# Will this change to a Trainium2 kernel pass its check?

The kernel runs 3 model parts in a row (gpt2xl, stablelm, starcoder3) on the 8 cores of one Trainium2 chip. It is written with Tile and Bass and kept as a source tree under src/, which a build step joins into one file. The check builds it, runs it in the instruction-level simulator with the race detector on, and compares the outputs with a reference. The source before the change passes.

## The change

~~~diff
--- a/src/common/down.py
+++ b/src/common/down.py
@@ -2,7 +2,7 @@
 from src.common.context import BF16, F32
 def new_part(cx, width):
     cx.parts += 1
-    return cx.arena.tile("part", [128, width], BF16, cx.parts % 3)
+    return cx.arena.tile("part", [128, width], BF16, cx.parts % 2)
 def partial_rows(cx, part, hid, kt, weights, width, cut):
     for lo in range(0, width, cut):
         acc = cx.arena.bank("acc", [128, cut], F32)
--- a/src/common/stream.py
+++ b/src/common/stream.py
@@ -5,10 +5,11 @@
     def __init__(self, cx):
         self.cx, self.loads = cx, 0
         self.ring = [cx.tc.alloc_semaphore(f"stream{i}") for i in range(RING)]
-    def load(self, tile, pieces, queues=("sync",), after=None):
+    def load(self, tile, pieces, queues=("sync",), after=None, short=False):
         sem = self.ring[self.loads % RING]
         self.loads += 1
-        pieces = [p for piece in pieces for p in short_runs(*piece)]
+        if short:
+            pieces = [p for piece in pieces for p in short_runs(*piece)]
         with self.cx.tc.tile_critical(name=f"load{self.loads}", done={(sem, 16 * len(pieces)): [tile]}):
             if after is not None:
                 self.cx.nc.sync.keepalive_nop([self.cx.nc.sync.lower_ap(after)])
@@ -39,7 +40,7 @@
             pieces = []
             for index, src in sources:
                 pieces += tiled(t[(slice(None), slice(None), *index)], src[128 * lo : min(rows, 128 * hi)], min(rows, 128 * hi) - 128 * lo)
-            cx.stream.load(t, pieces, after=after)
+            cx.stream.load(t, pieces, after=after, short=True)
             self.tiles.append(t)
             self.parts += [t[:, k] for k in range(hi - lo)]
     def __getitem__(self, k):
--- a/src/gpt2xl/config.py
+++ b/src/gpt2xl/config.py
@@ -5,6 +5,7 @@
 LAST_HEAD = 24 * HEAD
 FF_OWN, FF_LOCAL = 768, 256
 TILES = TOKENS // 128
+STEPS = ((0, 1), (2, 3), (4, 5))
 CHUNKS = {"A": (0, 1), "B": (2, 3, 4, 5)}
 EPS = 1e-5
 KT = ktiles(D)
--- a/src/gpt2xl/ln1.py
+++ b/src/gpt2xl/ln1.py
@@ -1,7 +1,6 @@
 from src.common import evac, mm, norms
 from src.common.context import BF16, F32
-from src.gpt2xl.config import CHUNKS, D, EPS, KT, OWN, PIECES, ROW_CHUNKS, TILES, span
-SECOND = (2, 3, 4, 5, "own")
+from src.gpt2xl.config import D, EPS, KT, OWN, PIECES, ROW_CHUNKS, TILES
 def load(cx, st, tiles, queues=("sync",)):
     x = cx.ins["gpt2xl_x"]
     for j in tiles:
@@ -9,7 +8,7 @@
             t = st.x[j] = cx.arena.tile("xo", [96, D], BF16)
             cx.stream.load(t, [(t[OWN * i : OWN * i + OWN], x[cx.own(128 * i, OWN, OWN), :]) for i in range(TILES)], queues)
         else:
-            t = st.x[j] = cx.arena.tile("x", [128, D], BF16, j % 4)
+            t = st.x[j] = cx.arena.tile("x", [128, D], BF16, j)
             cx.stream.load(t, [(t, x[128 * j : 128 * j + 128, :])], queues)
 def start(cx, st):
     st.hT = cx.arena.tile("hT", [128, 13, 768], BF16)
@@ -23,14 +22,14 @@
         n = st.n[j] = cx.arena.tile("no" if j == "own" else "n", list(st.x[j].shape), BF16, 0 if j == "own" else j % 4)
         norms.normalize(cx, n, st.x[j], stats[i], act=i % 2 == 1)
         yield
-def columns(cx, st, name, ring):
+def columns(cx, st, js, ring):
     gain, bias = (lambda k: cx.vec("g_a", k)), (lambda k: cx.vec("b_a", k))
-    if name == "own":
+    if js == "own":
         yield from norms.rows_to_columns(cx, st.hTo, [(st.n["own"], 0)], PIECES, gain, bias, ring)
     else:
-        first, count = span(name)
-        tiles = [(st.n[j], 128 * j - first) for j in CHUNKS[name]]
-        yield from norms.rows_to_columns(cx, st.hT[:, :, first : first + count], tiles, PIECES, gain, bias, ring)
+        first = 128 * js[0]
+        tiles = [(st.n[j], 128 * j - first) for j in js]
+        yield from norms.rows_to_columns(cx, st.hT[:, :, first : first + 128 * len(js)], tiles, PIECES, gain, bias, ring)
 def residual(cx, st):
     st.xbT = cx.arena.tile("xbT", [128, 13, 96], F32)
     for g in (0, 7):
--- a/src/gpt2xl/mlp_down.py
+++ b/src/gpt2xl/mlp_down.py
@@ -17,7 +17,7 @@
     down.sum_in_columns(cx, y, local, boxes, [cx.consts.stack16] * len(js), KT)
     split_rows(lambda a, b, c: nc.vector.tensor_tensor(a, b, c, ALU.add), st.y0T[:, :, own], y, st.xd[:, :, own])
     yield
-    rows = st.rows[name] = cx.arena.tile("y0r", [n, D], BF16, 0 if name == "A" else 1 + js[0] // 2 % 2)
+    rows = st.rows[name] = cx.arena.tile("y0r" if name == "A" else "y0rB", [n, D], BF16, 0 if name == "A" else js[0] // 2 - 1)
     down.columns_to_rows(cx, rows, st.y0T[:, :, own], KT)
     for i, j in enumerate(js):
         box = st.y0[j]
--- a/src/gpt2xl/plan.py
+++ b/src/gpt2xl/plan.py
@@ -5,7 +5,7 @@
 from src.gpt2xl.config import CHUNKS, D, FF_LOCAL, FF_OWN, LAST_HEAD, QKV, own_span, span
 LN2_PHASES = {"A": ("attn", "attn"), "B": ("ob", "mlpA")}
 REGIONS = [
-    Region("x", 3200, "ln1", "qkv", 4), Region("n", 3200, "ln1", "qkv", 4), Region("xo", 3200, "ln1", "qkv"), Region("no", 3200, "ln1", "qkv"),
+    Region("x", 3200, "ln1", "qkv", 6), Region("n", 3200, "ln1", "qkv", 4), Region("xo", 3200, "ln1", "qkv"), Region("no", 3200, "ln1", "qkv"),
     Region("hT", 19968, "ln1", "qkv"), Region("hTo", 2496, "ln1", "qkv"), Region("xbT", 4992, "ln1", "ob"),
     Region("w3", 14976, "ln1", "qkv"), Region("w2", 3328, "ln1", "qkv"), Region("w24", 4992, "ln1", "qkv"), Region("wo", 41600, "ln1", "ob"),
     Region("wup", 19968, "ln1", "mlpB"), Region("wupL", 6656, "ln1", "mlpA"),
@@ -18,15 +18,15 @@
     Region("mask24", 1536, "qkv", "attn"), Region("keys24", 3072, "ln1", "qkv"), Region("tok24", 4, "ln1", "qkv"),
     Region("mixT", 2496, "ln1", "ob"), Region("h2o", 2496, "attn", "mlpA"),
     Region("hidA", 3072, "mlpA", "mlpA"), Region("hidB", 6144, "mlpB", "l3c"), Region("hidL", 384, "attn", "l3c"),
-    Region("part", 4096, "mlpA", "l3c", 3), Region("xd", 4992, "attn", "l3c"),
-    Region("y0T", 2496, "mlpA", "l3c"), Region("y0r", 3200, "mlpA", "l3c", 3),
+    Region("part", 4096, "mlpA", "l3c", 2), Region("xd", 4992, "attn", "l3c"),
+    Region("y0T", 2496, "mlpA", "l3c"), Region("y0r", 3200, "mlpA", "l3c"), Region("y0rB", 3200, "l3b", "l3c", 2),
     Region("bv", 384, "ln1", "qkv"), Region("bkv", 256, "ln1", "qkv"),
     *(Region("ln2" + c + s, n * own_span(c)[1] * 13, *LN2_PHASES[c]) for c in CHUNKS for s, n in (("_x", 4), ("_t", 4), ("_sq", 2))),
     *(Region("ln2" + c + s, 4 * own_span(c)[1], *LN2_PHASES[c]) for c in CHUNKS for s in ("_mean", "_rstd", "_bits")),
 ]
 BOXES = {"kv24": ([96, 8, 128], "ln1", "attn"), "mix": ([128, 8, QKV], "ln1", "ob"), "h2A": ([128, 8, 13, 32], "ln1", "mlpA")}
 MIDDLE_BOXES = {"h2B": ([128, 8, 13, 64], "ob", "mlpB"), **{f"part{j}": ([128, D], "ob", "mlpA") for j in (0, 1)},
-                **{f"y0_{j}": ([128, D], "ob", "l3c") for j in (0, 1)}}
+                "y0_0": ([128, D], "ob", "l3a"), "y0_1": ([128, D], "ob", "l2n")}
 LATE_BOXES = {f"part{j}": ([128, D], "l3a", "l3c") for j in range(2, 6)}
 PUSHES, MIDDLE_PUSHES, LATE_PUSHES = 1 + 6 + 1, 1 + 2 + 2, 8
 def early_vectors(cx):
--- a/src/gpt2xl/qkv.py
+++ b/src/gpt2xl/qkv.py
@@ -1,6 +1,6 @@
 from src.common import evac, mm
 from src.common.context import ALU, BF16, F32
-from src.gpt2xl.config import CHUNKS, KP, QKV, span
+from src.gpt2xl.config import KP, QKV
 def start(cx, st):
     nc = cx.nc
     st.q01, st.q2, *st.k = (cx.arena.tile("qk", [128, 768], BF16, i) for i in range(5))
@@ -15,8 +15,8 @@
     yield
 def scaled(cx, out, in_, bias):
     cx.nc.vector.tensor_scalar(out, in_, bias, 0.125, ALU.add, ALU.mult)
-def chunk(cx, st, name):
-    first, count = span(name)
+def chunk(cx, st, js):
+    first, count = 128 * js[0], 128 * len(js)
     cols, w, v = slice(first, first + count), st.w3, cx.vec
     lhs = {"q01": lambda k: w[k][:, 0, 0:128], "k01": lambda k: w[k][:, 1, 0:128], "q2": lambda k: st.w2[:, k, :]}
     for m, at in lhs.items():
@@ -31,7 +31,7 @@
             scaled(cx, st.q2[0:64, cols], acc[0:64], v("q2")[0:64])
             evac.shift(cx, st.k[2][0:64, cols], acc[64:128], v("q2")[64:128], act=True)
         yield
-    for j in CHUNKS[name]:
+    for j in js:
         acc = cx.arena.bank("acc", [128, QKV], F32)
         mm.accumulate(cx, acc, [(st.hT[:, k, 128 * j : 128 * j + 128], w[k][:, 2, :]) for k, _ in KP])
         cx.nc.vector.tensor_tensor(st.v[:, j, :], acc, st.bv, ALU.add)
--- a/src/schedule.py
+++ b/src/schedule.py
@@ -7,11 +7,11 @@
 from src.common.stream import Stream
 from src.common.weave import by_hand, chain, run as run_stages, weave
 from src.gpt2xl import attention, head24, ln1, ln2, mlp_down, mlp_up, oproj, plan, qkv
-from src.gpt2xl.config import D
+from src.gpt2xl.config import D, STEPS
 from src.stablelm import down as down2, gate_up, norm as norm2, output as output2, plan as plan2
 from src.stablelm.config import D as D2
 from src.starcoder3 import cache, mix, norm as norm3, oproj as oproj3, plan as plan3, qkv as qkv3, scores
-PHASES = ["ln1", "qkv", "attn", "ob", "mlpA", "mlpB", "l2a", "l2b", "l3a", "l3b", "l3c"]
+PHASES = ["ln1", "qkv", "attn", "ob", "mlpA", "mlpB", "l2n", "l2a", "l2b", "l3a", "l3b", "l3c"]
 RINGS = {"acc": [(0, 1), (1, 1)], "tr": [(2, 1)], "mix": [(3, 1)], "wide": [(4, 2), (6, 2)], "half": [(4, 1), (6, 1)],
          "quad": [(4, 1), (5, 1), (6, 1), (7, 1)], "triple": [(4, 3)], "pair": [(0, 2)]}
 BOXES2 = plan2.BOXES | plan3.EARLY_BOXES
@@ -32,13 +32,18 @@
         layers(cx)
 def layers(cx):
     nc = cx.nc
-    st, st2, st3 = SimpleNamespace(x={}, x2={}, hid={}, sums={}, mix={}, rows={}), SimpleNamespace(wgu=[]), SimpleNamespace()
+    st, st2, st3 = SimpleNamespace(x={}, x2={}, hid={}, sums={}, mix={}, rows={}), SimpleNamespace(wgu=[], parts=[]), SimpleNamespace()
     ln1.load(cx, st, (0, 1))
     cx.consts, cx.vec = Consts(cx), Vectors()
     vectors = [cx.vec.load(cx, "vec0", plan.early_vectors(cx), "scalar")]
     plan.small_loads(cx, st)
     plan.qkv_loads(cx, st)
-    ln1.load(cx, st, (2, 3))
+    ln1.load(cx, st, (2, 3, 4, 5))
+    ln1.load(cx, st, ("own",), ("scalar",))
+    vectors += [cx.vec.load(cx, f"vec{i + 1}", v(cx), "scalar") for i, v in enumerate((plan.late_vectors, plan2.vectors, plan3.vectors))]
+    plan.last_head_loads(cx, st)
+    plan.o_loads(cx, st)
+    plan.up_loads(cx, st)
     ln1.start(cx, st)
     cx.ex = Exchange(cx)
     cx.ex.open(tiles(cx, plan.BOXES), plan.PUSHES)
@@ -46,25 +51,7 @@
     oproj.start(cx, st)
     head24.start(cx, st)
     with by_hand(cx):
-        run_stages(ln1.statistics(cx, st, (0, 1), 0))
-        cx.vec.turn(cx, vectors[0])
-        ln1.load(cx, st, (4, 5, "own"))
-        plan.last_head_loads(cx, st)
-        vectors += [cx.vec.load(cx, f"vec{i + 1}", v(cx), "sync") for i, v in enumerate((plan.late_vectors, plan2.vectors, plan3.vectors))]
-        plan.o_loads(cx, st)
-        plan.up_loads(cx, st)
-        run_stages(ln1.columns(cx, st, "A", "quad"), qkv.third_head(cx, st))
-        second = ln1.statistics(cx, st, ln1.SECOND, 2)
-        weave(qkv.chunk(cx, st, "A"), second)
-        weave(chain(ln1.columns(cx, st, "B", "acc"), ln1.columns(cx, st, "own", "acc")), attention.tiles(cx, st, (0, 1)))
-        weave(qkv.chunk(cx, st, "B"), chain(head24.project(cx, st), ln1.residual(cx, st)))
-        for v in vectors[1:]:
-            cx.vec.turn(cx, v)
-        plan.down_loads(cx, st)
-        ln2.start(cx, st)
-        mlp_up.start(cx, st)
-        weave(attention.tiles(cx, st, (2, 3, 4, 5)), chain(head24.attend(cx, st), oproj.chunk(cx, st, "A"), ln2.chunk(cx, st, "A")))
-        run_stages(mlp_up.local(cx, st, "A"))
+        first_half(cx, st, st2, st3, vectors)
         gathered = nc.dram_tensor("y0_gathered", [4, 128, D], BF16)
         gathered1 = nc.dram_tensor("y1_gathered", [2, 128, D2], BF16)
         cx.ex.open(tiles(cx, plan.MIDDLE_BOXES), plan.MIDDLE_PUSHES)
@@ -77,22 +64,45 @@
         weave(mlp_up.chunk(cx, st, "B"), mlp_down.finish(cx, st, "A", (0, 1)))
         plan2.gate_up_loads(cx, st2, (2, 3), after=st.y0[1])
         plan2.down_loads(cx, st2)
-        plan3.qkv_loads(cx, st3)
+        plan3.query_loads(cx, st3)
         cx.ex.open(tiles(cx, BOXES2), plan2.PUSHES + plan3.EARLY_PUSHES)
         run_stages(norm2.run(cx, st2, st.y0), gate_up.run(cx, st2))
-        plan3.value_loads(cx, st3)
+        plan3.key_loads(cx, st3)
         qkv3.rotation(cx, st3)
         cache.start(cx, st3)
         run_stages(down2.run(cx, st2, ("spec16", "spec8")))
-        run_stages(cache.run(cx, st3))
+        plan3.value_loads(cx, st3, after=cx.ex.boxes["spec8"])
         plan3.o_loads(cx, st3)
         cx.ex.open(tiles(cx, BOXES3) | {"y0_rest": gathered[:], "y1_gathered": gathered1[:]}, plan.LATE_PUSHES + plan2.LATE_PUSHES + plan3.PUSHES)
-        weave(chain(norm3.run(cx, st3, st.y0[0]), qkv3.run(cx, st3)), mlp_down.tile(cx, st, "B", 2))
-        weave(chain(norm3.residual(cx, st3), scores.queries(cx, st3), scores.new_keys(cx, st3), scores.run(cx, st3)), mlp_down.tile(cx, st, "B", 3))
-        weave(mix.run(cx, st3), chain(mlp_down.finish(cx, st, "B", (2, 3)), mlp_down.tile(cx, st, "B", 4)))
-        weave(chain(mix.columns(cx, st3), oproj3.run(cx, st3)), chain(mlp_down.tile(cx, st, "B", 5), output2.run(cx, st2, st.rows["A"])))
-        run_stages(mlp_down.finish(cx, st, "B", (4, 5)))
+        third_layer(cx, st, st2, st3)
     cx.ex.close()
+def first_half(cx, st, st2, st3, vectors):
+    a, b, c = STEPS
+    run_stages(ln1.statistics(cx, st, a, 0))
+    cx.vec.turn(cx, vectors[0])
+    run_stages(ln1.columns(cx, st, a, "quad"), qkv.third_head(cx, st))
+    weave(qkv.chunk(cx, st, a), ln1.statistics(cx, st, b, 2))
+    run_stages(ln1.columns(cx, st, b, "acc"))
+    weave(qkv.chunk(cx, st, b), (attention.tiles(cx, st, a), 2), ln1.statistics(cx, st, c, 4))
+    run_stages(ln1.columns(cx, st, c, "acc"))
+    weave(qkv.chunk(cx, st, c), (attention.tiles(cx, st, b), 2), ln1.statistics(cx, st, ("own",), 6))
+    plan.down_loads(cx, st)
+    plan3.key_value_loads(cx, st3)
+    for v in vectors[1:]:
+        cx.vec.turn(cx, v)
+    ln2.start(cx, st)
+    mlp_up.start(cx, st)
+    head = chain(ln1.columns(cx, st, "own", "acc"), head24.project(cx, st), ln1.residual(cx, st), head24.attend(cx, st))
+    weave(attention.tiles(cx, st, c), (chain(head, oproj.chunk(cx, st, "A"), ln2.chunk(cx, st, "A")), 2))
+    run_stages(mlp_up.local(cx, st, "A"))
+def third_layer(cx, st, st2, st3):
+    weave(norm3.run(cx, st3, st.y0[0]), cache.run(cx, st3))
+    weave(qkv3.run(cx, st3), mlp_down.tile(cx, st, "B", 2))
+    weave(chain(norm3.residual(cx, st3), scores.queries(cx, st3), scores.new_keys(cx, st3), scores.run(cx, st3)),
+          chain(output2.run(cx, st2, st.rows["A"]), mlp_down.tile(cx, st, "B", 3)))
+    weave(mix.run(cx, st3), chain(mlp_down.finish(cx, st, "B", (2, 3)), mlp_down.tile(cx, st, "B", 4)))
+    weave(chain(mix.columns(cx, st3), oproj3.run(cx, st3)), mlp_down.tile(cx, st, "B", 5))
+    run_stages(mlp_down.finish(cx, st, "B", (4, 5)))
 def tiles(cx, boxes):
     return {n: cx.arena.tile("box_" + n, s, BF16) for n, (s, _, _) in boxes.items()}
 def shape_bytes(shape):
--- a/src/stablelm/config.py
+++ b/src/stablelm/config.py
@@ -11,4 +11,6 @@
     if m < 12:
         return [(128 * m, 128, 0)]
     return [(1536, 64, 0), (0, 64, 64)] if m == 12 else [(128 * m - Y0, 128, 0)]
+GATE, TAIL, UP = 0, FF_OWN, FF_OWN + 64
+WIDTH = UP + FF_OWN
 
--- a/src/stablelm/gate_up.py
+++ b/src/stablelm/gate_up.py
@@ -1,17 +1,19 @@
 from src.common import mm
 from src.common.context import ACT, ALU, BF16, F32
-from src.stablelm.config import FF_OWN, TOKENS
+from src.stablelm.config import FF_OWN, GATE, TAIL, TOKENS, UP
 def run(cx, st):
     nc = cx.nc
     st.hid = cx.arena.tile("hid2", [128, 6, 256], BF16)
     nc.gpsimd.memset(st.hid[:, :, TOKENS:], 0.0)
+    for t in st.parts:
+        nc.vector.tensor_copy(t[:, :, TAIL : TAIL + 64], t[:, :, UP + FF_OWN - 64 :])
     project = lambda out, col: mm.accumulate(cx, out, [(st.wgu[k][:, col : col + 128], st.hT[:, k, :]) for k in range(16)])
     for m in range(6):
         both = m < 5
         acc = cx.arena.bank("acc", [128, 2, TOKENS], F32)
-        project(acc[:, 0], 128 * m)
+        project(acc[:, 0], GATE + 128 * m)
         if both:
-            project(acc[:, 1], FF_OWN + 64 + 128 * m)
+            project(acc[:, 1], UP + 128 * m)
         rows = slice(0, 128 if both else 64)
         up = acc[:, 1] if both else acc[64:128, 0]
         act = cx.arena.tile("silu", [128, TOKENS], F32, m % 2)
--- a/src/stablelm/plan.py
+++ b/src/stablelm/plan.py
@@ -1,33 +1,31 @@
 from src.common.arena import Region
 from src.common.context import BF16
 from src.common.stream import Weights, tiled
-from src.stablelm.config import D, FF_OWN, Y0
+from src.stablelm.config import D, FF_OWN, GATE, UP, WIDTH, Y0
 EIGHT = ("core_a", "core_b", "hbm")
 SHARDS = {"stablelm_w_gate": (None, EIGHT), "stablelm_w_up": (None, EIGHT), "stablelm_w_down": (EIGHT, None)}
 REGIONS = [
-    Region("wgu", 16 * 1408 * 2, "mlpA", "l2a"), Region("wdn2", 6 * D * 2, "mlpA", "l2b"),
-    Region("n2", 3200, "l2a", "l2a", 2), Region("h2T", 16 * 192 * 2, "l2a", "l2a"),
+    Region("wgu", 16 * WIDTH * 2, "mlpA", "l2a"), Region("wdn2", 6 * D * 2, "mlpA", "l2b"),
+    Region("n2", 3200, "l2n", "l2n", 2), Region("h2T", 16 * 192 * 2, "l2n", "l2a"),
     Region("silu", 768, "l2a", "l2a", 2), Region("hid2", 6 * 256 * 2, "l2a", "l2b"),
-    Region("y1T", 1024, "l3c", "l3c"), Region("y1r", 4096, "l3c", "l3c"),
+    Region("y1T", 1024, "l3b", "l3c"), Region("y1r", 4096, "l3b", "l3c"),
 ]
-BOXES = {"d2_0": ([128, D], "l2a", "l3c"), "d2_1": ([128, D], "l2a", "l3c")}
+BOXES = {"d2_0": ([128, D], "l2n", "l3c"), "d2_1": ([128, D], "l2n", "l3c")}
 PUSHES, LATE_PUSHES = 2, 2
 def vectors(cx):
     return [(n + "2", [(0, 0, v[:Y0]), (25, 0, v[Y0 + 384 :]), (26, 0, v[Y0 : Y0 + 384])]) for n in "gb" for v in [cx.ins[f"stablelm_{n}_m"]]]
 def gate_up_loads(cx, st, parts, after=None):
-    ins, half, row_bytes = cx.ins, FF_OWN, 2 * 2 * FF_OWN
-    columns = [("w_gate", 0, half, 0), ("w_up", half - 64, half, half), ("w_up", 0, half - 64, half + 64)]
     for lo, hi in ((4 * p, 4 * p + 4) for p in parts):
-        t = cx.arena.tile("wgu", [128, hi - lo, 2 * half], BF16, at=lo * row_bytes)
+        t = cx.arena.tile("wgu", [128, hi - lo, WIDTH], BF16, at=lo * WIDTH * 2)
         pieces = []
-        for name, a, b, at in columns:
-            w, out = ins["stablelm_" + name], slice(at, at + b - a)
+        for name, at in (("w_gate", GATE), ("w_up", UP)):
+            w, out = cx.ins["stablelm_" + name], slice(at, at + FF_OWN)
             if lo < 12:
-                pieces += tiled(t[:, :, out], w[128 * lo : 128 * hi, a:b], 128 * (hi - lo))
+                pieces += tiled(t[:, :, out], w[128 * lo : 128 * hi], 128 * (hi - lo))
             else:
-                pieces += [(t[0:64, 0, out], w[1536:Y0, a:b]), (t[64:128, 0, out], w[Y0 + 384 :, a:b])]
-                pieces += tiled(t[:, 1:4, out], w[Y0 : Y0 + 384, a:b], 384)
-        cx.stream.load(t, pieces, after=after)
+                pieces += [(t[0:64, 0, out], w[1536:Y0]), (t[64:128, 0, out], w[Y0 + 384 :])] + tiled(t[:, 1:4, out], w[Y0 : Y0 + 384], 384)
+        cx.stream.load(t, pieces, after=after, short=True)
+        st.parts.append(t)
         st.wgu += [t[:, k] for k in range(hi - lo)]
 def down_loads(cx, st):
     st.wdn = Weights(cx, "wdn2", [D], [((), cx.ins["stablelm_w_down"][:, :])], FF_OWN, (3,), pad=False)
--- a/src/starcoder3/cache.py
+++ b/src/starcoder3/cache.py
@@ -1,13 +1,11 @@
 from src.common import evac, mm
 from src.common.context import BF16
-from src.starcoder3.plan import cache_pieces
-from src.starcoder3.config import BLOCKS, HEAD, KEYS, PAIRS, PAST
+from src.starcoder3.config import BLOCKS, KEYS, PAIRS, PAST
 def start(cx, st):
     st.kT = cx.arena.tile("kT3", [128, PAIRS, KEYS], BF16)
 def run(cx, st):
     for i in range(PAIRS):
-        k = cx.arena.tile("kn", [128, BLOCKS, HEAD], BF16, i % 2)
-        cx.stream.load(k, cache_pieces(k, cx.ins["starcoder3_k_past"], i))
+        k = st.kn[i]
         turned = cx.arena.bank("wide", [128, BLOCKS, 128], BF16)
         for b in range(BLOCKS):
             mm.transpose(cx, turned[:, b, :], k[:, b, :])
--- a/src/starcoder3/plan.py
+++ b/src/starcoder3/plan.py
@@ -7,9 +7,9 @@
     "w_q": (None, EIGHT), "b_q": (EIGHT,), "w_k": (None, EIGHT), "b_k": (EIGHT,), "w_v": (None, EIGHT), "b_v": (EIGHT,),
     "k_past": (EIGHT, None, None, None), "v_past": (EIGHT, None, None, None), "w_o": (None, EIGHT), "b_o": (EIGHT,)}.items()}
 REGIONS = [
-    Region("wq3", 24 * OWN_COLS * 2, "l2a", "l3a"), Region("wkv3", 24 * 64 * 2, "l2a", "l3a"), Region("wo3", 24 * OWN_COLS * 2, "l3a", "l3c"),
-    Region("kn", BLOCKS * 128 * 2, "l2b", "l2b", 2), Region("kT3", PAIRS * KEYS * 2, "l2b", "l3b"), Region("v3", BLOCKS * 128 * 2, "l2b", "l3c", PAIRS),
-    Region("rot", 256, "l2b", "l3b"), Region("sgn", 4, "l2b", "l2b"), Region("bo3", OWN_COLS * 2, "l2b", "l3b"),
+    Region("wq3", 24 * OWN_COLS * 2, "l2n", "l3a"), Region("wkv3", 24 * 64 * 2, "attn", "l3a"), Region("wo3", 24 * OWN_COLS * 2, "l3a", "l3c"),
+    Region("kn", BLOCKS * 128 * 2, "l2b", "l3a", 6), Region("kT3", PAIRS * KEYS * 2, "l2b", "l3b"), Region("v3", BLOCKS * 128 * 2, "l2b", "l3c", PAIRS),
+    Region("rot", 256, "l2b", "l3b"), Region("sgn", 4, "l2b", "l3a"), Region("bo3", OWN_COLS * 2, "l2b", "l3b"),
     Region("x3T", 768, "l3a", "l3b"), Region("h3T", 1152, "l3a", "l3a"), Region("x3r", D * 2, "l3b", "l3b"), Region("x3o", OWN_COLS * 4, "l3b", "l3c"),
     *(Region("ln3" + n, size, "l3a", "l3a") for n, size in (("_c", 1536), ("_sq", 768), ("_t", 1536), ("_mean", 96), ("_rstd", 96), ("_bits", 96))),
     Region("q3T", 3 * TOKENS * 2, "l3a", "l3a"), Region("kv3T", TOKENS * 2, "l3a", "l3a"), Region("q3r", 448 * 2, "l3a", "l3b"),
@@ -17,7 +17,7 @@
     Region("p3", KEYS * 2, "l3b", "l3c", 2), Region("pt3", BLOCKS * 128 * 2, "l3c", "l3c", 2), Region("ptl", 256, "l3c", "l3c", 2),
     Region("mix3", 144, "l3c", "l3c"), Region("mix3r", OWN_COLS * 2, "l3c", "l3c"), Region("m3T", 24 * TOKENS * 2, "l3c", "l3c"), Region("y2o", OWN_COLS * 2, "l3c", "l3c"),
 ]
-EARLY_BOXES = {"spec16": ([128, Y1], "l2a", "l3a"), "spec8": ([64, Y1], "l2a", "l3a")}
+EARLY_BOXES = {"spec16": ([128, Y1], "l2n", "l3a"), "spec8": ([64, Y1], "l2n", "l3a")}
 BOXES = {"q3": ([24, OWN_COLS], "l3a", "l3b"), "kv3": ([1, 3, 2, 8, 32], "l3a", "l3c"), "m3": ([24, 8, OWN_COLS], "l3a", "l3c"),
          "y2": ([24, 8, OWN_COLS], "l3a", "l3c")}
 EARLY_PUSHES, PUSHES = 2, 2 + 1 + 1
@@ -25,17 +25,22 @@
     v = {k[11:]: a for k, a in cx.ins.items() if k.startswith("starcoder3_")}
     return [("g3", [(0, 0, v["g_a"])]), ("b3", [(0, 0, v["b_a"])]), ("bq3", [(0, 0, v["b_q"])]), ("bkv3", [(0, 0, v["b_k"]), (0, 32, v["b_v"])]),
             *((n, [(0, 0, v[n][0]), (1, 0, v[n][0])]) for n in ("cos", "sin"))]
-def qkv_loads(cx, st):
+def query_loads(cx, st):
+    st.wq = Weights(cx, "wq3", [OWN_COLS], [((), cx.ins["starcoder3_w_q"][:, :])], D, (12,))
+def key_value_loads(cx, st):
     ins = cx.ins
-    st.wq = Weights(cx, "wq3", [OWN_COLS], [((), ins["starcoder3_w_q"][:, :])], D, (12,))
     st.wkv = Weights(cx, "wkv3", [2, 32], [((i,), ins["starcoder3_" + n][:, :]) for i, n in enumerate(("w_k", "w_v"))], D)
 def cache_pieces(dst, cache, i):
     src = cache[i // 2, i % 2].rearrange("(p b) e -> p b e", b=BLOCKS)
     return [(dst[:, a:b], src[:, a:b]) for a, b in ((0, 4), (4, 8), (8, 11))]
-def value_loads(cx, st):
+def key_loads(cx, st):
+    st.kn = [cx.arena.tile("kn", [128, BLOCKS, HEAD], BF16, i) for i in range(PAIRS)]
+    for i, k in enumerate(st.kn):
+        cx.stream.load(k, cache_pieces(k, cx.ins["starcoder3_k_past"], i))
+def value_loads(cx, st, after):
     st.v = [cx.arena.tile("v3", [128, BLOCKS, HEAD], BF16, i) for i in range(PAIRS)]
     for i in range(PAIRS):
-        cx.stream.load(st.v[i], cache_pieces(st.v[i], cx.ins["starcoder3_v_past"], i))
+        cx.stream.load(st.v[i], cache_pieces(st.v[i], cx.ins["starcoder3_v_past"], i), after=after if i == 0 else None)
     st.bo = cx.arena.tile("bo3", [TOKENS, OWN_COLS], BF16)
     cx.stream.load(st.bo, [(st.bo, cx.ins["starcoder3_b_o"][:].partition_broadcast(TOKENS))])
 def o_loads(cx, st):
~~~

## Review

The change moves loads, boxes and arena regions, and adds phase l2n between mlpB and l2a. How does arena.py place regions by phase?

~~~text
$ cat -n src/common/arena.py | sed -n '1,80p'
1	import random
2	from dataclasses import dataclass
3	PARTITION_BYTES = 212_480
4	BANK_BYTES = 2048
5	@dataclass(frozen=True)
6	class Region:
7	    name: str
8	    bytes: int
9	    first: str
10	    last: str
11	    slots: int = 1
12	    @property
13	    def span(self):
14	        return -(-self.bytes // 32) * 32 * self.slots
15	def place(regions, live, rank):
16	    placed, offsets, top = [], {}, 0
17	    for r in sorted(regions, key=rank):
18	        a, b = live[r.name]
19	        at = 0
20	        for lo, hi, first, last in placed:
21	            if first <= b and a <= last and lo < at + r.span:
22	                at = max(at, hi)
23	        offsets[r.name] = at
24	        top = max(top, at + r.span)
25	        placed.append((at, at + r.span, a, b))
26	        placed.sort()
27	    return offsets, top
28	def fit(regions, phases, tries=400):
29	    live = {r.name: (phases.index(r.first), phases.index(r.last)) for r in regions}
30	    best = None
31	    for seed in range(tries):
32	        shake = random.Random(seed)
33	        weight = {r.name: r.span * (1 + (seed > 0) * shake.uniform(-0.6, 0.6)) for r in regions}
34	        offsets, top = place(regions, live, lambda r: (-weight[r.name], r.name))
35	        if best is None or top < best[1]:
36	            best = offsets, top
37	        if top <= PARTITION_BYTES:
38	            return best
39	    raise AssertionError(f"SBUF plan needs {best[1]} bytes per partition")
40	class Arena:
41	    def __init__(self, tc, stack, regions, phases, rings):
42	        self.regions = {r.name: r for r in regions}
43	        self.offsets, self.top = fit(regions, phases)
44	        self.sbuf = stack.enter_context(tc.sbuf_pool(name="arena", bufs=1))
45	        self.psum = stack.enter_context(tc.psum_pool(name="banks", bufs=1))
46	        self.rings, self.turn, self.made = rings, dict.fromkeys(rings, 0), 0
47	    def tile(self, name, shape, dtype, slot=0, at=0):
48	        r = self.regions[name]
49	        size = dtype_bytes(dtype)
50	        for n in shape[1:]:
51	            size *= n
52	        assert at + size <= r.bytes and slot < r.slots, (name, shape, at + size, r.bytes)
53	        self.made += 1
54	        where = self.offsets[name] + slot * (r.span // r.slots) + at
55	        return self.sbuf.tile(list(shape), dtype, offset=where, name=f"{name}_{self.made}", tag=f"{name}_{self.made}")
56	    def bank(self, ring, shape, dtype):
57	        runs = self.rings[ring]
58	        first, count = runs[self.turn[ring] % len(runs)]
59	        self.turn[ring] += 1
60	        size = dtype_bytes(dtype)
61	        for n in shape[1:]:
62	            size *= n
63	        assert size <= count * BANK_BYTES, (ring, shape)
64	        self.made += 1
65	        return self.psum.tile(list(shape), dtype, offset=first * BANK_BYTES, name=f"{ring}_{self.made}", tag=f"{ring}_{self.made}")
66	def dtype_bytes(dtype):
67	    return 4 if "32" in str(dtype) else 2
~~~

arena.py lines 15 to 39 place regions from their sizes and declared phases, and line 55 makes each tile at a fixed offset with its own tag; nothing there compares a tile's actual use with those phases. What is the present order of stages in schedule.py?

~~~text
$ cat -n src/schedule.py | sed -n '1,80p'
1	from contextlib import ExitStack
2	from types import SimpleNamespace
3	from src.common.arena import Arena, Region
4	from src.common.consts import Consts, Vectors
5	from src.common.context import BF16, Context
6	from src.common.exchange import Exchange
7	from src.common.stream import Stream
8	from src.common.weave import by_hand, chain, run as run_stages, weave
9	from src.gpt2xl import attention, head24, ln1, ln2, mlp_down, mlp_up, oproj, plan, qkv
10	from src.gpt2xl.config import D
11	from src.stablelm import down as down2, gate_up, norm as norm2, output as output2, plan as plan2
12	from src.stablelm.config import D as D2
13	from src.starcoder3 import cache, mix, norm as norm3, oproj as oproj3, plan as plan3, qkv as qkv3, scores
14	PHASES = ["ln1", "qkv", "attn", "ob", "mlpA", "mlpB", "l2a", "l2b", "l3a", "l3b", "l3c"]
15	RINGS = {"acc": [(0, 1), (1, 1)], "tr": [(2, 1)], "mix": [(3, 1)], "wide": [(4, 2), (6, 2)], "half": [(4, 1), (6, 1)],
16	         "quad": [(4, 1), (5, 1), (6, 1), (7, 1)], "triple": [(4, 3)], "pair": [(0, 2)]}
17	BOXES2 = plan2.BOXES | plan3.EARLY_BOXES
18	BOXES3 = plan.LATE_BOXES | plan3.BOXES
19	ALL_BOXES = plan.BOXES | plan.MIDDLE_BOXES | BOXES2 | BOXES3
20	COMMON = [
21	    Region("ones", 256, "ln1", "l3c"), Region("ident", 256, "ln1", "l3c"), Region("causal", 256, "ln1", "attn"),
22	    Region("stack16", 32, "ln1", "l3c"), Region("stack8", 32, "ln1", "l3c"), *(Region(f"vec{i}", 256, "ln1", "l3c") for i in range(4)), *(Region(f"vec{i}_rows", 128, "ln1", "qkv") for i in range(4)),
23	    Region("ln_stats", 120, "ln1", "l2a", 7), *(Region("ln_" + n, 64, "ln1", "l2a", 7) for n in ("mv", "rstd", "bits", "var", "low")),
24	]
25	def run(tc, ins, outs):
26	    cx = Context(tc, ins, outs)
27	    cx.core, cx.parts, cx.lows = tc.nc.partition_id(), 0, 0
28	    with ExitStack() as stack:
29	        boxes = [Region("box_" + n, shape_bytes(s), a, b) for n, (s, a, b) in ALL_BOXES.items()]
30	        cx.arena = Arena(tc, stack, COMMON + plan.REGIONS + plan2.REGIONS + plan3.REGIONS + boxes, PHASES, RINGS)
31	        cx.stream = Stream(cx)
32	        layers(cx)
33	def layers(cx):
34	    nc = cx.nc
35	    st, st2, st3 = SimpleNamespace(x={}, x2={}, hid={}, sums={}, mix={}, rows={}), SimpleNamespace(wgu=[]), SimpleNamespace()
36	    ln1.load(cx, st, (0, 1))
37	    cx.consts, cx.vec = Consts(cx), Vectors()
38	    vectors = [cx.vec.load(cx, "vec0", plan.early_vectors(cx), "scalar")]
39	    plan.small_loads(cx, st)
40	    plan.qkv_loads(cx, st)
41	    ln1.load(cx, st, (2, 3))
42	    ln1.start(cx, st)
43	    cx.ex = Exchange(cx)
44	    cx.ex.open(tiles(cx, plan.BOXES), plan.PUSHES)
45	    qkv.start(cx, st)
46	    oproj.start(cx, st)
47	    head24.start(cx, st)
48	    with by_hand(cx):
49	        run_stages(ln1.statistics(cx, st, (0, 1), 0))
50	        cx.vec.turn(cx, vectors[0])
51	        ln1.load(cx, st, (4, 5, "own"))
52	        plan.last_head_loads(cx, st)
53	        vectors += [cx.vec.load(cx, f"vec{i + 1}", v(cx), "sync") for i, v in enumerate((plan.late_vectors, plan2.vectors, plan3.vectors))]
54	        plan.o_loads(cx, st)
55	        plan.up_loads(cx, st)
56	        run_stages(ln1.columns(cx, st, "A", "quad"), qkv.third_head(cx, st))
57	        second = ln1.statistics(cx, st, ln1.SECOND, 2)
58	        weave(qkv.chunk(cx, st, "A"), second)
59	        weave(chain(ln1.columns(cx, st, "B", "acc"), ln1.columns(cx, st, "own", "acc")), attention.tiles(cx, st, (0, 1)))
60	        weave(qkv.chunk(cx, st, "B"), chain(head24.project(cx, st), ln1.residual(cx, st)))
61	        for v in vectors[1:]:
62	            cx.vec.turn(cx, v)
63	        plan.down_loads(cx, st)
64	        ln2.start(cx, st)
65	        mlp_up.start(cx, st)
66	        weave(attention.tiles(cx, st, (2, 3, 4, 5)), chain(head24.attend(cx, st), oproj.chunk(cx, st, "A"), ln2.chunk(cx, st, "A")))
67	        run_stages(mlp_up.local(cx, st, "A"))
68	        gathered = nc.dram_tensor("y0_gathered", [4, 128, D], BF16)
69	        gathered1 = nc.dram_tensor("y1_gathered", [2, 128, D2], BF16)
70	        cx.ex.open(tiles(cx, plan.MIDDLE_BOXES), plan.MIDDLE_PUSHES)
71	        st.y0 = {j: cx.ex.boxes[f"y0_{j}"] if j < 2 else gathered[j - 2] for j in range(6)}
72	        run_stages(oproj.chunk(cx, st, "B"))
73	        plan2.gate_up_loads(cx, st2, (0, 1))
74	        weave(mlp_up.chunk(cx, st, "A"), (ln2.chunk(cx, st, "B"), 2))
75	        st.y0T = cx.arena.tile("y0T", [128, 13, 96], BF16)
76	        run_stages(mlp_down.tile(cx, st, "A", 0), mlp_down.tile(cx, st, "A", 1), mlp_up.local(cx, st, "B"))
77	        weave(mlp_up.chunk(cx, st, "B"), mlp_down.finish(cx, st, "A", (0, 1)))
78	        plan2.gate_up_loads(cx, st2, (2, 3), after=st.y0[1])
79	        plan2.down_loads(cx, st2)
80	        plan3.qkv_loads(cx, st3)
~~~

schedule.py line 60 has head24.project before the line 63 down_loads; the change puts plan.down_loads, key_value_loads, ln2.start and mlp_up.start first. Which regions, such as hTo, no and w24, end at qkv, and which start at attn?

~~~text
$ cat -n src/gpt2xl/plan.py | sed -n '1,66p'
1	import numpy as np
2	from src.common.arena import Region
3	from src.common.context import BF16, F32
4	from src.common.stream import Weights
5	from src.gpt2xl.config import CHUNKS, D, FF_LOCAL, FF_OWN, LAST_HEAD, QKV, own_span, span
6	LN2_PHASES = {"A": ("attn", "attn"), "B": ("ob", "mlpA")}
7	REGIONS = [
8	    Region("x", 3200, "ln1", "qkv", 4), Region("n", 3200, "ln1", "qkv", 4), Region("xo", 3200, "ln1", "qkv"), Region("no", 3200, "ln1", "qkv"),
9	    Region("hT", 19968, "ln1", "qkv"), Region("hTo", 2496, "ln1", "qkv"), Region("xbT", 4992, "ln1", "ob"),
10	    Region("w3", 14976, "ln1", "qkv"), Region("w2", 3328, "ln1", "qkv"), Region("w24", 4992, "ln1", "qkv"), Region("wo", 41600, "ln1", "ob"),
11	    Region("wup", 19968, "ln1", "mlpB"), Region("wupL", 6656, "ln1", "mlpA"),
12	    Region("wdn", 19200, "attn", "l3c"), Region("wdnL", 6400, "attn", "l3c"),
13	    Region("qk", 1536, "ln1", "attn", 5), Region("v", 2304, "ln1", "attn"),
14	    Region("p", 1536, "qkv", "attn", 3), Region("pt", 1536, "qkv", "attn", 3), Region("mixr", 384, "qkv", "attn", 2),
15	    Region("small", 32, "ln1", "l3c", 9),
16	    Region("p24", 1536, "attn", "attn"), Region("pt24", 1536, "attn", "attn"),
17	    Region("kvr", 256, "qkv", "attn"), Region("q24", 192, "ln1", "attn"), Region("k24", 1536, "ln1", "attn"),
18	    Region("mask24", 1536, "qkv", "attn"), Region("keys24", 3072, "ln1", "qkv"), Region("tok24", 4, "ln1", "qkv"),
19	    Region("mixT", 2496, "ln1", "ob"), Region("h2o", 2496, "attn", "mlpA"),
20	    Region("hidA", 3072, "mlpA", "mlpA"), Region("hidB", 6144, "mlpB", "l3c"), Region("hidL", 384, "attn", "l3c"),
21	    Region("part", 4096, "mlpA", "l3c", 3), Region("xd", 4992, "attn", "l3c"),
22	    Region("y0T", 2496, "mlpA", "l3c"), Region("y0r", 3200, "mlpA", "l3c", 3),
23	    Region("bv", 384, "ln1", "qkv"), Region("bkv", 256, "ln1", "qkv"),
24	    *(Region("ln2" + c + s, n * own_span(c)[1] * 13, *LN2_PHASES[c]) for c in CHUNKS for s, n in (("_x", 4), ("_t", 4), ("_sq", 2))),
25	    *(Region("ln2" + c + s, 4 * own_span(c)[1], *LN2_PHASES[c]) for c in CHUNKS for s in ("_mean", "_rstd", "_bits")),
26	]
27	BOXES = {"kv24": ([96, 8, 128], "ln1", "attn"), "mix": ([128, 8, QKV], "ln1", "ob"), "h2A": ([128, 8, 13, 32], "ln1", "mlpA")}
28	MIDDLE_BOXES = {"h2B": ([128, 8, 13, 64], "ob", "mlpB"), **{f"part{j}": ([128, D], "ob", "mlpA") for j in (0, 1)},
29	                **{f"y0_{j}": ([128, D], "ob", "l3c") for j in (0, 1)}}
30	LATE_BOXES = {f"part{j}": ([128, D], "l3a", "l3c") for j in range(2, 6)}
31	PUSHES, MIDDLE_PUSHES, LATE_PUSHES = 1 + 6 + 1, 1 + 2 + 2, 8
32	def early_vectors(cx):
33	    v = {k[7:]: a for k, a in cx.ins.items() if k.startswith("gpt2xl_")}
34	    q, k = v["b_q"], v["b_k"]
35	    return [("g_a", [(0, 0, v["g_a"])]), ("b_a", [(0, 0, v["b_a"])]), ("q01", [(0, 0, q[cx.own(0, QKV, 128)])]), ("k01", [(0, 0, k[cx.own(0, QKV, 128)])]),
36	            ("q2", [(0, 0, q[cx.own(128, QKV, 64)]), (1, 0, k[cx.own(128, QKV, 64)])]), ("q24", [(0, 0, q[LAST_HEAD:])]), ("b_o", [(0, 0, v["b_o"])])]
37	def late_vectors(cx):
38	    v = {k[7:]: a for k, a in cx.ins.items() if k.startswith("gpt2xl_")}
39	    return [*((n, [(0, 0, v[n])]) for n in ("g_m", "b_m", "b_down")), ("b_up", [(0, 0, v["b_up"][cx.own(0, FF_OWN, FF_OWN)])]),
40	            ("b_upL", [(0, 0, v["b_up"][8 * FF_OWN :])])]
41	def small_loads(cx, st):
42	    ins, load = cx.ins, cx.stream.load
43	    st.bv = cx.arena.tile("bv", [128, QKV], BF16)
44	    load(st.bv, [(st.bv, ins["gpt2xl_b_v"][cx.own(0, QKV, QKV)].partition_broadcast(128))], ("scalar",))
45	    st.bkv = cx.arena.tile("bkv", [96, 2, 64], BF16)
46	    load(st.bkv, [(st.bkv[:, i], ins["gpt2xl_" + n][LAST_HEAD:].partition_broadcast(96)) for i, n in enumerate(("b_k", "b_v"))], ("scalar",))
47	    numbers = np.array([[128 * j + 16 * c + a for j in range(6) for a in range(16)] for c in range(8)], np.float32)
48	    table = cx.nc.inline_tensor(numbers, "own_tokens")
49	    st.tok24 = cx.arena.tile("tok24", [96, 1], F32)
50	    load(st.tok24, [(st.tok24, table[cx.own(0, 1, 1), :].rearrange("o p -> p o"))], ("scalar",))
51	def qkv_loads(cx, st):
52	    names, ins = ("w_q", "w_k", "w_v"), cx.ins
53	    st.w3 = Weights(cx, "w3", [3, QKV], [((i,), ins["gpt2xl_" + n][:, cx.own(0, QKV, QKV)]) for i, n in enumerate(names)], D, (6,))
54	def last_head_loads(cx, st):
55	    names, ins = ("w_q", "w_k", "w_v"), cx.ins
56	    st.w24 = Weights(cx, "w24", [3, 64], [((i,), ins["gpt2xl_" + n][:, LAST_HEAD:]) for i, n in enumerate(names)], D)
57	def o_loads(cx, st):
58	    st.wo = Weights(cx, "wo", [D], [((), cx.ins["gpt2xl_w_o"])], D, (3, 6, 9))
59	def up_loads(cx, st):
60	    up = cx.ins["gpt2xl_w_up"]
61	    st.wup = Weights(cx, "wup", [FF_OWN], [((), up[:, cx.own(0, FF_OWN, FF_OWN)])], D, (6,))
62	    st.wupL = Weights(cx, "wupL", [FF_LOCAL], [((), up[:, 8 * FF_OWN :])], D)
63	def down_loads(cx, st):
64	    down = cx.ins["gpt2xl_w_down"]
65	    st.wdn = Weights(cx, "wdn", [D], [((), down[cx.own(0, FF_OWN, FF_OWN), :])], FF_OWN, (3,))
66	    st.wdnL = Weights(cx, "wdnL", [D], [((), down[8 * FF_OWN :, :])], FF_LOCAL)
~~~

The head24 stage now follows allocations that belong to phase attn. Which tiles does head24 allocate and read in project and attend?

~~~text
$ cat -n src/gpt2xl/head24.py | sed -n '1,53p'
1	from src.common import evac, mm, softmax
2	from src.common.consts import MASKED
3	from src.common.context import ALU, BF16, F32
4	from src.gpt2xl import qkv
5	from src.gpt2xl.config import KP
6	def start(cx, st):
7	    st.q24 = cx.arena.tile("q24", [128, 96], BF16)
8	    cx.nc.gpsimd.memset(st.q24[64:128], 0.0)
9	    st.k24 = cx.arena.tile("k24", [128, 768], BF16)
10	    cx.nc.gpsimd.memset(st.k24[64:128], 0.0)
11	    st.keys24 = cx.arena.tile("keys24", [96, 768], F32)
12	    cx.nc.gpsimd.iota(st.keys24, [[16, 8], [128, 6], [1, 16]], base=0, channel_multiplier=0, allow_small_or_imprecise_dtypes=True)
13	def project(cx, st):
14	    w = st.w24
15	    acc = cx.arena.bank("acc", [96, 2, 64], F32)
16	    mm.accumulate(cx, acc, [(st.hTo[:, k, :], w[k][:, 1:3, :]) for k, _ in KP])
17	    rows = cx.arena.tile("kvr", [96, 2, 64], BF16)
18	    cx.nc.vector.tensor_tensor(rows, acc, st.bkv, ALU.add)
19	    cx.ex.gather_side(cx.ex.boxes["kv24"], rows.rearrange("p i c -> p (i c)"))
20	    acc = cx.arena.bank("acc", [64, 96], F32)
21	    mm.accumulate(cx, acc, [(w[k][:, 0, :], st.hTo[:, k, :]) for k, _ in KP])
22	    qkv.scaled(cx, st.q24[0:64], acc, cx.vec("q24")[0:64])
23	    st.mask24 = cx.arena.tile("mask24", [96, 768], BF16)
24	    cx.nc.vector.tensor_scalar(st.mask24, st.keys24, st.tok24, MASKED, ALU.is_gt, ALU.mult)
25	    yield
26	def attend(cx, st):
27	    nc, ident, kv = cx.nc, cx.consts.ident, cx.ex.boxes["kv24"]
28	    keys = st.k24
29	    turned = cx.arena.bank("tr", [64, 8, 96], BF16)
30	    for r in range(8):
31	        mm.transpose(cx, turned[:, r, :], kv[:, r, 0:64])
32	    evac.copy(cx, keys[0:64], turned.rearrange("e r t -> e (r t)"))
33	    yield
34	    s = cx.arena.bank("pair", [96, 768], F32)
35	    for lo, hi in ((0, 512), (512, 768)):
36	        nc.tensor.matmul(s[:, lo:hi], st.q24, keys[:, lo:hi], start=True, stop=False)
37	        nc.tensor.matmul(s[:, lo:hi], ident[:96, :96], st.mask24[:, lo:hi], start=False, stop=True)
38	    p = cx.arena.tile("p24", [96, 768], BF16)
39	    sums, low = (cx.arena.tile("small", [96, 1], F32, i) for i in (7, 8))
40	    softmax.exponentials(cx, p, sums, s, 1.0, low)
41	    nc.vector.reciprocal(sums, sums)
42	    nc.vector.tensor_scalar_mul(p, p, sums)
43	    yield
44	    pt = cx.arena.tile("pt24", [96, 8, 96], BF16)
45	    turned = cx.arena.bank("tr", [96, 8, 96], BF16)
46	    for r in range(8):
47	        mm.transpose(cx, turned[:, r, :], p[:, 96 * r : 96 * r + 96])
48	    evac.copy(cx, pt, turned)
49	    yield
50	    mix = cx.arena.bank("acc", [64, 96], F32)
51	    mm.accumulate(cx, mix, [(kv[:, r, 64:128], pt[:, r, :]) for r in range(8)])
52	    evac.copy(cx, st.mixT[0:64, 12, :], mix)
53	    yield
~~~

Regions no, hTo, w24, keys24, tok24, xo and bkv end at qkv (plan.py lines 8 to 23), while head24 lines 16, 21 and 24 read four of them; wdn, wdnL, xd, h2o start at attn. What does the library do with a pool tile made at a fixed offset over one that is still in use: wait, refuse, or fault?

~~~text
$ grep -rnE 'overlap|offset=|released|deadlock|evict' docs
(library or docs, not printed)
~~~

docs 02-tile.md lines 48 to 65 cover offset tiles. What does that page promise when an older tile is read after a newer overlapping tile was written?

~~~text
$ cat -n docs/trainium-docs/programming-models/02-tile.md | sed -n '44,70p'
(library or docs, not printed)
~~~

Page 02-tile.md line 48 says that, for tiles placed by offset, Tile holds a tile's first write back until the last use of any earlier-written tile on the same bytes is over, so a late read of hTo should hold back a newer write on its bytes. Which engines write ln2.start tiles?

~~~text
$ cat -n src/gpt2xl/ln2.py | sed -n '1,18p'
1	from src.common import norms
2	from src.common.context import ALU, BF16, F32
3	from src.gpt2xl.config import D, EPS, KT, own_span
4	def start(cx, st):
5	    st.xd = cx.arena.tile("xd", [128, 13, 96], F32)
6	    st.h2o = cx.arena.tile("h2o", [128, 13 * 96], BF16)
7	def own(st, name):
8	    o, n = own_span(name)
9	    return st.h2o[:, 13 * o : 13 * (o + n)].rearrange("p (k c) -> p k c", k=13)
10	def chunk(cx, st, name):
11	    o, n = own_span(name)
12	    x = st.x2[name]
13	    b = cx.vec("b_down", 0, 13).unsqueeze(2).to_broadcast([128, 13, n])
14	    cx.nc.vector.tensor_tensor(st.xd[:, :, o : o + n], x, b, ALU.add)
15	    tiles = [(k, r) for k, _, r in KT]
16	    yield from norms.columns(cx, own(st, name), x, x, tiles, D, EPS, cx.vec("g_m", 0, 13), cx.vec("b_m", 0, 13), "ln2" + name)
17	    cx.ex.gather_side(cx.ex.boxes["h2" + name].rearrange("p r k c -> p r (k c)"), st.h2o[:, 13 * o : 13 * (o + n)])
18	    yield
~~~

In ln2.py, start only makes the tiles xd and h2o and writes neither. Does mlp_up.start write a tile before head24 reads the older tiles?

~~~text
$ cat -n src/gpt2xl/mlp_up.py | sed -n '1,24p'
1	from src.common import mm
2	from src.common.context import ACT, BF16, F32
3	from src.gpt2xl import ln2
4	from src.gpt2xl.config import KP, OWN, own_span, span
5	def start(cx, st):
6	    st.hidL = cx.arena.tile("hidL", [128, 2, 96], BF16)
7	def chunk(cx, st, name):
8	    count, n = span(name)[1], own_span(name)[1]
9	    box = cx.ex.boxes["h2" + name]
10	    st.hid[name] = cx.arena.tile("hid" + name, [128, 6, count], BF16)
11	    for m in range(6):
12	        acc = cx.arena.bank("acc", [128, 8, n], F32)
13	        mm.accumulate(cx, acc, [(st.wup[k][:, 128 * m : 128 * m + 128], box[:, :, k, :]) for k, _ in KP])
14	        out = st.hid[name][:, m, :].rearrange("p (j r a) -> p r j a", r=8, a=OWN)
15	        cx.nc.scalar.activation(out, acc.rearrange("p r (j a) -> p r j a", a=OWN), ACT.Gelu_apprx_tanh, bias=cx.vec("b_up", m))
16	        yield
17	def local(cx, st, name):
18	    o, n = own_span(name)
19	    h = ln2.own(st, name)
20	    for m in range(2):
21	        acc = cx.arena.bank("acc", [128, n], F32)
22	        mm.accumulate(cx, acc, [(st.wupL[k][:, 128 * m : 128 * m + 128], h[:, k, :]) for k, _ in KP])
23	        cx.nc.scalar.activation(st.hidL[:, m, o : o + n], acc, ACT.Gelu_apprx_tanh, bias=cx.vec("b_upL", m))
24	        yield
~~~

Start of ln2 and mlp_up writes nothing; xd is written in ln2.chunk, which follows head in the chain, so those do not cross hTo readers. How does down.py take part tiles, now that two slots remain?

~~~text
$ cat -n src/common/down.py | sed -n '1,27p'
1	from src.common import evac, mm
2	from src.common.context import BF16, F32
3	def new_part(cx, width):
4	    cx.parts += 1
5	    return cx.arena.tile("part", [128, width], BF16, cx.parts % 3)
6	def partial_rows(cx, part, hid, kt, weights, width, cut):
7	    for lo in range(0, width, cut):
8	        acc = cx.arena.bank("acc", [128, cut], F32)
9	        mm.accumulate(cx, acc, [(hid(k, r), weights[k][:r, lo : lo + cut]) for k, _, r in kt])
10	        evac.copy(cx, part[:, lo : lo + cut], acc)
11	        yield
12	def sum_in_columns(cx, out, first, boxes, stacks, columns):
13	    nc = cx.nc
14	    for m, col, n in columns:
15	        for i, (lhsT, rhs, rows) in enumerate(first(m)):
16	            nc.tensor.matmul(out[rows, m, :], lhsT, rhs, start=i == 0 or rows.start > 0, stop=True, skip_group_check=True)
17	        for i, ((box, at), stack) in enumerate(zip(boxes, stacks)):
18	            cols = slice(at, at + stack.shape[1])
19	            nc.tensor.matmul(out[:n, m, cols], box[:, col : col + n], stack, start=False, stop=True, skip_group_check=True)
20	def columns_to_rows(cx, out, x, columns):
21	    n = x.shape[2]
22	    turned = cx.arena.bank("wide", [n, out.shape[1]], BF16)
23	    for m, col, rows in columns:
24	        mm.transpose(cx, turned[:, col : col + rows], x[:rows, m, :])
25	    half = out.shape[1] // 2
26	    evac.copy(cx, out[:, :half], turned[:, :half], act=True)
27	    evac.copy(cx, out[:, half:], turned[:, half:], act=False)
~~~

When does mlp_down take a part and push it?

~~~text
$ cat -n src/gpt2xl/mlp_down.py | sed -n '1,26p'
1	from src.common import down
2	from src.common.context import ALU, BF16, F32, ktiles
3	from src.gpt2xl.config import CHUNKS, D, DOWN_CUT, FF_OWN, KT, OWN, own_span
4	from src.gpt2xl.oproj import split_rows
5	def tile(cx, st, name, j):
6	    at = 128 * (j - CHUNKS[name][0])
7	    hid = st.hid[name]
8	    part = down.new_part(cx, D)
9	    yield from down.partial_rows(cx, part, lambda k, r: hid[:r, k, at : at + 128], ktiles(FF_OWN), st.wdn, D, DOWN_CUT)
10	    cx.ex.scatter_rows(cx.ex.boxes[f"part{j}"], part)
11	def finish(cx, st, name, js):
12	    nc, o, n = cx.nc, OWN * js[0], OWN * len(js)
13	    own = slice(o, o + n)
14	    y = cx.arena.bank("acc" if n <= 32 else "wide", [128, 13, n], F32)
15	    local = lambda m: [(st.wdnL[i][:, 128 * m : 128 * m + w], st.hidL[:, i, own], slice(0, w)) for i in range(2) for w in [KT[m][2]]]
16	    boxes = [(cx.ex.boxes[f"part{j}"], OWN * i) for i, j in enumerate(js)]
17	    down.sum_in_columns(cx, y, local, boxes, [cx.consts.stack16] * len(js), KT)
18	    split_rows(lambda a, b, c: nc.vector.tensor_tensor(a, b, c, ALU.add), st.y0T[:, :, own], y, st.xd[:, :, own])
19	    yield
20	    rows = st.rows[name] = cx.arena.tile("y0r", [n, D], BF16, 0 if name == "A" else 1 + js[0] // 2 % 2)
21	    down.columns_to_rows(cx, rows, st.y0T[:, :, own], KT)
22	    for i, j in enumerate(js):
23	        box = st.y0[j]
24	        cx.ex.gather_rows(box, rows[OWN * i : OWN * i + OWN])
25	        cx.nc.sync.dma_start(cx.outs[0][128 * j : 128 * j + 128, :], box)
26	    yield
~~~

Does the second layer's down take parts of its own?

~~~text
$ cat -n src/stablelm/down.py | sed -n '1,11p'
1	from src.common import down
2	from src.common.context import BF16
3	from src.stablelm.config import D, DOWN_CUT, KT_HID
4	def run(cx, st, boxes):
5	    for j in (0, 1):
6	        part = down.new_part(cx, D)
7	        yield from down.partial_rows(cx, part, lambda k, r: st.hid[:r, k, 128 * j : 128 * j + 128], KT_HID, st.wdn, D, DOWN_CUT)
8	        if j == 0:
9	            for name, rows in zip(boxes, (slice(1, 33, 2), slice(33, 49, 2))):
10	                cx.ex.gather_rows(cx.ex.boxes[name], part[rows, :])
11	        cx.ex.scatter_rows(cx.ex.boxes[f"d2_{j}"], part)
~~~

Box y0_1 now ends at l2n. What does the second layer's norm read from y0 in the new phase l2n?

~~~text
$ cat -n src/stablelm/norm.py | sed -n '1,14p'
1	from src.common import norms
2	from src.common.context import BF16
3	from src.stablelm.config import EPS, PIECES, REPEATS, ROW_CHUNKS, TOKENS, Y0
4	def run(cx, st, y0):
5	    tiles = []
6	    x = [y0[0], y0[1][:64]]
7	    stats = yield from norms.row_stats(cx, x, ROW_CHUNKS, EPS, 0)
8	    for j, s in enumerate(stats):
9	        n = cx.arena.tile("n2", [x[j].shape[0], Y0], BF16, j)
10	        norms.normalize(cx, n, x[j], s, act=j == 1)
11	        tiles.append((n, 128 * j))
12	    yield
13	    st.hT = cx.arena.tile("h2T", [128, 16, TOKENS], BF16)
14	    yield from norms.rows_to_columns(cx, st.hT, tiles, PIECES, lambda k: cx.vec("g2", k), lambda k: cx.vec("b2", k), "quad", REPEATS)
~~~

Does the changed kernel build and match the reference?

## Verdict

1. The change moves phases, boxes, loads and stages, cuts part to two slots and pads wgu.
2. Phase hazard: hTo, w24 and keys24 end at qkv, but head now reads them after down_loads and key_value_loads are emitted. By 02-tile.md line 48 the newer first write waits for the older last use.
3. ln2.start and mlp_up.start write nothing; xd is written in ln2.chunk, after head. The waiting loads feed nothing in head, so no cycle shows.
4. y0_1 is read by stablelm/norm.py line 6 in l2n; norm3.run receives y0_0 in l3a, where the change now ends that box.
5. Part slots: mlp_down.py and stablelm/down.py fill one part and push it before the next; a reused slot waits.
6. gate_up: TAIL at 704 receives the last 64 up columns, and blocks 0 to 4 read from UP, so the values agree.
7. The risk that weighs most is the arena fit below 212480 bytes. Larger kn, x and wgu raise the load; the packing was not run, so it stays open, and likely fits.
8. Likely outcome: the kernel passes.

Forecast: passes.

## The check

~~~text
tile_stack_gpt2xl_stablelm_starcoder3.py: 37 modules, 1243 lines
Relative error of output 0 in the simulator: 3.837e-03
Relative error of output 1 in the simulator: 5.463e-03
Relative error of output 2 in the simulator: 6.046e-03
1 passed
~~~

## What the pass rests on

The changed kernel passed with errors of 3.8e-03 to 6.0e-03, so none of the weighed hazards fired. The last gate block reads columns TAIL to TAIL + 64. Where does gate_up.py copy them relative to its matmuls?

~~~text
$ cat -n src/stablelm/gate_up.py | sed -n '1,22p'
1	from src.common import mm
2	from src.common.context import ACT, ALU, BF16, F32
3	from src.stablelm.config import FF_OWN, GATE, TAIL, TOKENS, UP
4	def run(cx, st):
5	    nc = cx.nc
6	    st.hid = cx.arena.tile("hid2", [128, 6, 256], BF16)
7	    nc.gpsimd.memset(st.hid[:, :, TOKENS:], 0.0)
8	    for t in st.parts:
9	        nc.vector.tensor_copy(t[:, :, TAIL : TAIL + 64], t[:, :, UP + FF_OWN - 64 :])
10	    project = lambda out, col: mm.accumulate(cx, out, [(st.wgu[k][:, col : col + 128], st.hT[:, k, :]) for k in range(16)])
11	    for m in range(6):
12	        both = m < 5
13	        acc = cx.arena.bank("acc", [128, 2, TOKENS], F32)
14	        project(acc[:, 0], GATE + 128 * m)
15	        if both:
16	            project(acc[:, 1], UP + 128 * m)
17	        rows = slice(0, 128 if both else 64)
18	        up = acc[:, 1] if both else acc[64:128, 0]
19	        act = cx.arena.tile("silu", [128, TOKENS], F32, m % 2)
20	        nc.scalar.activation(act[rows], acc[rows, 0], ACT.Silu)
21	        nc.vector.tensor_tensor(st.hid[rows, m, :TOKENS], act[rows], up, ALU.mult)
22	        yield
~~~

gate_up.py lines 8 and 9 copy the last 64 up columns into TAIL before the loop, and line 14 reads them at m equal to 5. Does the kernel fail when the same copy runs after the loop, with nothing else changed?

The change no longer loads the last 64 up columns next to the gate columns. The vector copy in gate_up.py lines 8 and 9 is what fills columns 704 to 767 of each wgu part, and its place ahead of the loop is the order at stake. With the same copy after the loop, the matmuls of line 14 at m equal to 5 read columns 640 to 767, of which 64 have not been written through these tiles. Tile can order the copy after that read, and the simulator should then stop at the read itself.

~~~diff
--- a/src/stablelm/gate_up.py
+++ b/src/stablelm/gate_up.py
@@ -5,8 +5,6 @@
     nc = cx.nc
     st.hid = cx.arena.tile("hid2", [128, 6, 256], BF16)
     nc.gpsimd.memset(st.hid[:, :, TOKENS:], 0.0)
-    for t in st.parts:
-        nc.vector.tensor_copy(t[:, :, TAIL : TAIL + 64], t[:, :, UP + FF_OWN - 64 :])
     project = lambda out, col: mm.accumulate(cx, out, [(st.wgu[k][:, col : col + 128], st.hT[:, k, :]) for k in range(16)])
     for m in range(6):
         both = m < 5
@@ -20,4 +18,6 @@
         nc.scalar.activation(act[rows], acc[rows, 0], ACT.Silu)
         nc.vector.tensor_tensor(st.hid[rows, m, :TOKENS], act[rows], up, ALU.mult)
         yield
+    for t in st.parts:
+        nc.vector.tensor_copy(t[:, :, TAIL : TAIL + 64], t[:, :, UP + FF_OWN - 64 :])
 
~~~

Likely a bad read: the build should pass, and the simulator should stop at a PE instruction of gate_up.py line 10 that reads a wgu tile, with a message of uninitialized bytes or of bytes potentially conflicting with an earlier tensor.

~~~text
tile_stack_gpt2xl_stablelm_starcoder3.py: 37 modules, 1243 lines
E   concourse.bass_interp.WorkerFailure: Worker process crashed during simulation: 1 (exit code 1), 2 (exit code 1), 3 (exit code 1), 4 (exit code 1), 5 (exit code 1), 6 (exit code 1), 7 (exit code 1), 8 (exit code 1)
E   Worker 1 raised RuntimeError: Attempt to read data for sbuf tensor wgu_274_1868 (id: 188) accessed memory that's potentially conflicting with
E     - wo_23_253 (debug: Some(OpDebugInfo(OpDebugInfoData { op_name: None, tensorizer_id: None, filename: Some("tile_stack_gpt2xl_stablelm_starcoder3.py"), lineno: Some(58), bass_funcname: Some("common_arena__Arena.tile"), kernel_name: Some("test_tile_stack_gpt2xl_stablelm_starcoder3:timed_kernel"), 
E    [len(self.mem_ids) = 295]
E   caused by RuntimeError: in instruction I-6030: OpDebugInfo(OpDebugInfoData { op_name: None, tensorizer_id: None, filename: Some("tile_stack_gpt2xl_stablelm_starcoder3.py"), lineno: Some(89), bass_funcname: Some("common_mm__accumulate"), kernel_name: Some("test_tile_stack_gpt2xl_stablelm_starcoder3:timed_kernel"), 
E   (The other workers' errors are in this exception's `raised`, and on stderr.)
1 failed
~~~

## Why

In src/stablelm/gate_up.py, the vector copy at lines 8 and 9 fills columns 704 to 767 of each wgu part from the last 64 up columns, ahead of the matmuls that read them when m is 5. The changed kernel passed with this order. With only the copy moved after the loop, all 8 workers crashed in simulation; worker 1 reported that a read of a wgu tile, in an instruction from mm.accumulate, met bytes potentially conflicting with a wo tile. The two part slots, the moved loads and phase l2n were not varied on their own, so the runs show only that they passed together. To carry away: where a load or a copy filled these wgu columns ahead of the matmuls that read them, the kernel passed, and where the copy came after them, it failed.

Read before the verdict: src/common/arena.py:1-80, src/schedule.py:1-80, src/gpt2xl/plan.py:1-66, src/gpt2xl/head24.py:1-53, docs/trainium-docs/programming-models/02-tile.md:44-70, src/gpt2xl/ln2.py:1-18, src/gpt2xl/mlp_up.py:1-24, src/common/down.py:1-27, src/gpt2xl/mlp_down.py:1-26, src/stablelm/down.py:1-11, src/stablelm/norm.py:1-14.
